# Will this change to a Trainium2 kernel pass its check?

The kernel runs 3 model parts in a row (bertb, ebf, cerebras) on the 8 cores of one Trainium2 chip. It is written with Tile and Bass and kept as a source tree under src/, which a build step joins into one file. The check builds it, runs it in the instruction-level simulator with the race detector on, and compares the outputs with a reference. The source before the change passes.

## The change

~~~diff
--- a/src/bertb/load.py
+++ b/src/bertb/load.py
@@ -8,9 +8,10 @@
     for key in ("b_q", "b_k", "b_v"):
         heads += [(key, i(key)[0:128], 128), (key + " c", i(key)[128:192], 64)]
     plain = [(key, i(key)[:], 128) for key in ("b_o", "g_a", "b_a", "b_up", "b_down", "g_m", "b_m")]
-    vec = Vectors(w, "b", w.arena.ring(7), heads + plain)
+    return Vectors(w, "b", heads + plain)
+def turn_vectors(w, vec):
+    vec.turn(w.arena.ring(7))
     vec.scaled("b_q scaled", "b_q", 2, SCALE)
-    return vec
 def start(w):
     x = w.ins["bertb_x"]
     raw = w.arena.tile("b.xn", [128, TOKENS // 128, 128 * BLOCKS])
--- a/src/cerebras/attention.py
+++ b/src/cerebras/attention.py
@@ -12,8 +12,8 @@
         lambda h, t: queries[:, h, :],
         lambda h: keys[:, h, :],
         lambda h, kt: values[:, kt, 128 * h:128 * (h + 1)],
+        lambda h, t: mask[:],
         done,
-        lambda h, t: mask[:],
     )
     return mix_t
 
--- a/src/cerebras/load.py
+++ b/src/cerebras/load.py
@@ -7,7 +7,7 @@
 def vectors(w):
     i = lambda key: w.ins["cerebras_" + key]
     keys = ("b_q", "b_k", "b_v", "g_a", "b_a", "b_o", "g_m", "b_m", "b_up", "b_down")
-    return Vectors(w, "c", w.arena.ring(7), [(key, i(key)[:], 128) for key in keys])
+    return Vectors(w, "c", [(key, i(key)[:], 128) for key in keys])
 def mask(w):
     p = np.arange(QUERIES)
     table = np.zeros((2, QUERIES, TOKENS), mybir.dt.np(BF16))
--- a/src/common/attend.py
+++ b/src/common/attend.py
@@ -1,46 +1,56 @@
-from src.common.linear import add_out, chain, copy_out
-from src.common.world import Act, Alu, Axis, BF16, F32
-def unit(w, cfg, rings, t, h, q, k, v, mix, bias=None):
-    nc, name, m, keys = w.nc, cfg.name, cfg.tile, cfg.keys
-    turn = t * cfg.heads + h
-    scores = rings["s"].tile([128, keys])
-    for lo in range(0, keys, 512):
-        hi = min(lo + 512, keys)
-        nc.tensor.matmul(scores[:m, lo:hi], q, k[:, lo:hi], start=True, stop=True)
-    stat = w.arena.tile(name + ".stat", [128, 4], F32, copy=turn % 4)
-    if bias is None:
-        source = scores[:m, :]
-        nc.vector.tensor_reduce(stat[:m, 0:1], source, Axis.X, Alu.max, negate=True)
-    else:
-        shifted = w.arena.tile(name + ".s", [128, keys], F32, copy=turn % 2)
-        source = shifted[:m, :]
-        nc.vector.tensor_tensor_reduce(source, scores[:m, :], bias, 1.0, -3.0e38, Alu.add, Alu.max, stat[:m, 1:2])
+from src.common.linear import chain, copy_out
+from src.common.world import Act, Alu, BF16, F32
+class Units:
+    def __init__(self, w, cfg, rings, q, k, v, bias, done):
+        self.w, self.cfg, self.rings = w, cfg, rings
+        self.q, self.k, self.v, self.bias, self.done = q, k, v, bias, done
+        self.p, self.pt, self.stat = {}, {}, {}
+    def tile(self, name, shape, dtype, copies, u):
+        return self.w.arena.tile(f"{self.cfg.name}.{name}", shape, dtype, copy=u % copies)
+    def scores(self, u):
+        cfg, nc, m = self.cfg, self.w.nc, self.cfg.tile
+        t, h = divmod(u, cfg.heads)
+        s = self.rings["s"].tile([128, cfg.keys])
+        for lo in range(0, cfg.keys, 512):
+            hi = min(lo + 512, cfg.keys)
+            nc.tensor.matmul(s[:m, lo:hi], self.q(h, t), self.k(h)[:, lo:hi], start=True, stop=True)
+        stat = self.stat[u] = self.tile("stat", [128, 4], F32, 4, u)
+        shifted = self.tile("s", [128, cfg.keys], F32, 2, u)
+        nc.vector.tensor_tensor_reduce(shifted[:m, :], s[:m, :], self.bias(h, t), 1.0, -3.0e38, Alu.add, Alu.max, stat[:m, 1:2])
         nc.vector.tensor_scalar(stat[:m, 0:1], stat[:m, 1:2], -1.0, None, Alu.mult)
-    p = w.arena.tile(name + ".p", [128, keys], copy=turn % 2)
-    nc.scalar.activation(p[:m, :], source, Act.Exp, bias=stat[:m, 0:1], accum_out=stat[:m, 2:3])
-    nc.vector.reciprocal(stat[:m, 3:4], stat[:m, 2:3])
-    tiles = keys // 128
-    pt = w.arena.tile(name + ".pt", [128, tiles, m], copy=turn % 2)
-    for lo in range(0, tiles, cfg.turn):
-        n = min(cfg.turn, tiles - lo)
-        turned = rings["t"].tile([128, n, m], BF16)
-        for i in range(n):
-            c = 128 * (lo + i)
-            nc.tensor.transpose(turned[:, i, :], p[:m, c:c + 128], w.identity[:m, :m])
-        copy_out(w, pt[:, lo:lo + n, :], turned[:])
-    out = rings["o"].tile([128, cfg.dim])
-    chain(nc, out[:m, :], [(pt[:, kt, :], v(kt)) for kt in range(tiles)])
-    nc.vector.tensor_scalar(mix, out[:m, :], stat[:m, 3:4], None, Alu.mult)
-def attend(w, cfg, rings, q, k, v, done, bias=None):
-    for t in range(cfg.tiles):
-        mix = w.arena.tile(cfg.name + ".mix", [128, cfg.heads * cfg.dim], copy=t % 2)
-        for h in range(cfg.heads):
-            view = mix[:cfg.tile, cfg.dim * h:cfg.dim * (h + 1)]
-            unit(w, cfg, rings, t, h, q(h, t), k(h), lambda kt: v(h, kt), view, bias and bias(h, t))
-        blocks = cfg.heads * cfg.dim // cfg.block
-        turned = rings["t"].tile([128, blocks, cfg.tile], BF16)
-        for b in range(blocks):
-            rows = mix[:cfg.tile, cfg.block * b:cfg.block * (b + 1)]
-            w.nc.tensor.transpose(turned[:cfg.block, b, :], rows, w.identity[:cfg.tile, :cfg.tile])
-        done(t, turned)
+        p = self.p[u] = self.tile("p", [128, cfg.keys], BF16, 2, u)
+        nc.scalar.activation(p[:m, :], shifted[:m, :], Act.Exp, bias=stat[:m, 0:1], accum_out=stat[:m, 2:3])
+    def turn(self, u):
+        cfg, nc, m = self.cfg, self.w.nc, self.cfg.tile
+        tiles = cfg.keys // 128
+        pt = self.pt[u] = self.tile("pt", [128, tiles, m], BF16, 2, u)
+        turned = self.rings["t"].tile([128, tiles, m], BF16)
+        for i in range(tiles):
+            nc.tensor.transpose(turned[:, i, :], self.p[u][:m, 128 * i:128 * (i + 1)], self.w.identity[:m, :m])
+        nc.vector.reciprocal(self.stat[u][:m, 3:4], self.stat[u][:m, 2:3])
+        copy_out(self.w, pt[:], turned[:])
+    def mix(self, u):
+        cfg, nc, m = self.cfg, self.w.nc, self.cfg.tile
+        t, h = divmod(u, cfg.heads)
+        if h == 0:
+            self.mixed = self.tile("mix", [128, cfg.heads * cfg.dim], BF16, 2, t)
+        out = self.rings["o"].tile([128, cfg.dim])
+        chain(nc, out[:m, :], [(self.pt[u][:, kt, :], self.v(h, kt)) for kt in range(cfg.keys // 128)])
+        nc.vector.tensor_scalar(self.mixed[:m, cfg.dim * h:cfg.dim * (h + 1)], out[:m, :], self.stat[u][:m, 3:4], None, Alu.mult)
+        if h == cfg.heads - 1:
+            blocks = cfg.heads * cfg.dim // cfg.block
+            turned = self.rings["t"].tile([128, blocks, m], BF16)
+            for b in range(blocks):
+                rows = self.mixed[:m, cfg.block * b:cfg.block * (b + 1)]
+                nc.tensor.transpose(turned[:cfg.block, b, :], rows, self.w.identity[:m, :m])
+            self.done(t, turned)
+def attend(w, cfg, rings, q, k, v, bias, done):
+    units, n = Units(w, cfg, rings, q, k, v, bias, done), cfg.tiles * cfg.heads
+    for step in range(n + 2):
+        if step < n:
+            units.scores(step)
+        if 1 <= step <= n:
+            units.turn(step - 1)
+        if step >= 2:
+            units.mix(step - 2)
 
--- a/src/common/exchange.py
+++ b/src/common/exchange.py
@@ -3,13 +3,13 @@
 from src.common.world import ALL, CORES
 POOL, SP = mybir.EngineType.Pool, mybir.EngineType.SP
 ARMS = 128
-def push(w, out, in_, **pattern):
+def push(w, out, in_, hold=False, **pattern):
     with w.tc.collective(replica_groups=ALL, shared_outs=[out], sems=1) as cc:
         (landed,) = cc.sems
         inc = cc.remote_dma_broadcast_einops(out, in_, remote_sem=landed, **pattern)
-        cc.wait_inc(landed, inc, acquire=[out])
+        cc.wait_inc(landed, inc, acquire=[out], block_collective=hold)
 def gather(w, every, mine):
-    push(w, every, mine, repeat="R p f -> S p R f")
+    push(w, every, mine, hold=True, repeat="R p f -> S p R f")
 class ToFirst:
     def __init__(self, w, every):
         self.w, self.every = w, every
--- a/src/common/vectors.py
+++ b/src/common/vectors.py
@@ -1,30 +1,28 @@
 from src.common.world import Alu, BF16, F32
 SPARE = 8
 class Vectors:
-    def __init__(self, w, name, ring, specs):
-        nc, self.first = w.nc, {}
-        rows = sum(v.shape[0] // width for _, v, width in specs)
-        self.w, self.free = w, rows
+    def __init__(self, w, name, specs):
+        self.w, self.name, self.first, self.stages = w, name, {}, []
+        rows = 0
+        for group in _groups(specs):
+            used = sum(n for *_, n in group)
+            stage = w.arena.tile(name + ".rows", [128, 128], copy=len(self.stages) % 2)
+            if any(width < 128 for _, _, width, _ in group):
+                w.nc.vector.memset(stage[:used, :], 0.0)
+            at = 0
+            for key, v, width, n in group:
+                w.nc.gpsimd.dma_start(out=stage[at:at + n, :width], in_=v.rearrange("(n p) -> n p", p=width))
+                self.first[key] = rows + at
+                at += n
+            self.stages.append((stage, rows, used))
+            rows += used
+        self.free = rows
         self.columns = w.arena.tile(name + ".vec", [128, rows + SPARE], F32)
-        base, group = 0, []
-        for spec in [*specs, None]:
-            n = spec[1].shape[0] // spec[2] if spec else 0
-            if spec is None or sum(g[3] for g in group) + n > 128:
-                used = sum(g[3] for g in group)
-                stage = w.arena.tile(name + ".rows", [128, 128], copy=base // 128 % 2)
-                if any(g[2] < 128 for g in group):
-                    nc.vector.memset(stage[:used, :], 0.0)
-                at = 0
-                for key, v, width, m in group:
-                    nc.gpsimd.dma_start(out=stage[at:at + m, :width], in_=v.rearrange("(n p) -> n p", p=width))
-                    self.first[key] = base + at
-                    at += m
-                turned = ring.tile([128, used], BF16)
-                nc.tensor.transpose(turned[:], stage[:used, :], w.identity[:used, :used])
-                nc.vector.tensor_copy(self.columns[:, base:base + used], turned[:])
-                base, group = base + used, []
-            if spec:
-                group.append((*spec, n))
+    def turn(self, ring):
+        for stage, base, used in self.stages:
+            turned = ring.tile([128, used], BF16)
+            self.w.nc.tensor.transpose(turned[:], stage[:used, :], self.w.identity[:used, :used])
+            self.w.nc.vector.tensor_copy(self.columns[:, base:base + used], turned[:])
     def scaled(self, key, source, n, factor):
         a, b = self.first[source], self.free
         self.w.nc.vector.tensor_scalar(self.columns[:, b:b + n], self.columns[:, a:a + n], factor, None, Alu.mult)
@@ -32,4 +30,14 @@
     def col(self, key, k=0, low=0, high=128):
         c = self.first[key] + k
         return self.columns[low:high, c:c + 1]
+def _groups(specs):
+    groups, used = [[]], 0
+    for key, v, width in specs:
+        n = v.shape[0] // width
+        if used + n > 128:
+            groups.append([])
+            used = 0
+        groups[-1].append((key, v, width, n))
+        used += n
+    return groups
 
--- a/src/ebf/attention.py
+++ b/src/ebf/attention.py
@@ -15,8 +15,8 @@
         lambda h, t: queries[h][:, m * t:m * (t + 1)],
         lambda h: keys[h],
         lambda h, kt: values[:, kt, 64 * h:64 * (h + 1)],
+        lambda h, t: bias[:, t, h, :],
         done,
-        lambda h, t: bias[:, t, h, :],
     )
     push(w, recv[:], mix_t[:], rearrange="R p c (S j) -> S p R c j")
     return recv
--- a/src/ebf/load.py
+++ b/src/ebf/load.py
@@ -12,7 +12,7 @@
     specs.append(("b_v", i("b_v")[:], 96))
     specs += [(key, i(key)[:], 128) for key in (*SIX, "b_in", "g_s", "b_s", "b_mup")]
     specs += [(key, i(key).rearrange("j n -> (j n)"), 128) for key in ("taps", "merge_taps")]
-    return Vectors(w, "e", w.arena.ring(7), specs)
+    return Vectors(w, "e", specs)
 def mask(w):
     table = np.ones((8, SEGMENTS, SPAN), mybir.dt.np(BF16))
     table[0, 0, :REACH] = 0
--- a/src/schedule.py
+++ b/src/schedule.py
@@ -46,6 +46,9 @@
     consts.make(w)
     b_vec = b_load.vectors(w)
     x_t = b_load.turn(w, x)
+    b_load.turn_vectors(w, b_vec)
+    e_vec = e_load.vectors(w)
+    c_vec = c_load.vectors(w)
     shifted = e_load.shifted_bias(w)
     mask = e_load.mask(w)
     causal = c_load.mask(w)
@@ -64,8 +67,8 @@
         maxima.step()
     own = b_qkv.own_tokens(w, x_t)
     recv = b_attention.attention(w, heads, b_vec, maxima)
-    e_vec = e_load.vectors(w)
-    c_vec = c_load.vectors(w)
+    e_vec.turn(w.arena.ring(2))
+    c_vec.turn(w.arena.ring(2))
     x1 = b_proj.proj(w, recv, own, b_vec)
     w.table(GELU)
     w.stream.advance("b.up")
@@ -78,9 +81,9 @@
     x = y[:, :, 64:160]
     w.stream.advance("e.in")
     mine, every = e_hand_in.start(w, x)
-    sent = b_out.send(w, y)
     ha, hg = e_hand_in.finish(w, mine, every, e_vec)
     w.stream.advance("e.qkv")
+    sent = b_out.send(w, y)
     q, k, v = e_qkv.qkv(w, ha, e_vec)
     w.stream.advance("e.att")
     recv = e_attention.attention(w, q, k, v, w.stream["e.bias"], e_vec)
~~~

## Review

The diff moves e_load.vectors and c_load.vectors ahead of shifted_bias in src/schedule.py, moves b_out.send behind the advance to "e.qkv", and splits the turns from the loads: the b vectors turn through ring 7, the e and c vectors through ring 2. What is the whole order of steps in src/schedule.py around these moves, and what runs between the loads and the turns?

~~~text
$ cat -n src/schedule.py | sed -n '30,109p'
30	from src.ebf import plan as e_plan
31	from src.ebf import proj as e_proj
32	from src.ebf import qkv as e_qkv
33	from src.ebf.config import MERGE_TAPS, NEAR, SEGMENTS, TAPS, WIDE
34	PE, ACT, DVE = mybir.EngineType.PE, mybir.EngineType.Activation, mybir.EngineType.DVE
35	def run(tc, ins, outs):
36	    with ExitStack() as stack:
37	        w = World(tc, ins, outs)
38	        w.arena = Arena(w, stack, [*consts.ITEMS, *b_plan.ITEMS, *e_plan.ITEMS, *c_plan.ITEMS])
39	        w.stream = Stream(w, [*b_plan.LOADS, *e_plan.LOADS, *c_plan.LOADS])
40	        with tc.manual_schedule(engines={PE, ACT, DVE}):
41	            layers(w)
42	def layers(w):
43	    x = b_load.start(w)
44	    w.table(EXP)
45	    w.stream.advance("b.in")
46	    consts.make(w)
47	    b_vec = b_load.vectors(w)
48	    x_t = b_load.turn(w, x)
49	    shifted = e_load.shifted_bias(w)
50	    mask = e_load.mask(w)
51	    causal = c_load.mask(w)
52	    w.stream.advance("b.qkv")
53	    e_load.position_bias(w, shifted)
54	    w.stream.advance("b.qkv 2")
55	    heads = b_qkv.Heads(w, x_t, b_vec)
56	    heads.keys(0)
57	    heads.queries(0)
58	    maxima = b_attention.Maxima(w, heads)
59	    for part in (heads.keys, heads.queries):
60	        part(1)
61	        maxima.step()
62	    for t in range(KEY_TILES):
63	        heads.values(t)
64	        maxima.step()
65	    own = b_qkv.own_tokens(w, x_t)
66	    recv = b_attention.attention(w, heads, b_vec, maxima)
67	    e_vec = e_load.vectors(w)
68	    c_vec = c_load.vectors(w)
69	    x1 = b_proj.proj(w, recv, own, b_vec)
70	    w.table(GELU)
71	    w.stream.advance("b.up")
72	    diag = e_load.diagonals(w, e_vec, "e.diag", "taps", TAPS)
73	    hid = b_ffn.up(w, x1, b_vec)
74	    w.table(EXP)
75	    w.stream.advance("b.down")
76	    diag3 = e_load.diagonals(w, e_vec, "e.diag3", "merge_taps", MERGE_TAPS)
77	    y = b_ffn.down(w, hid, x1, b_vec)
78	    x = y[:, :, 64:160]
79	    w.stream.advance("e.in")
80	    mine, every = e_hand_in.start(w, x)
81	    sent = b_out.send(w, y)
82	    ha, hg = e_hand_in.finish(w, mine, every, e_vec)
83	    w.stream.advance("e.qkv")
84	    q, k, v = e_qkv.qkv(w, ha, e_vec)
85	    w.stream.advance("e.att")
86	    recv = e_attention.attention(w, q, k, v, w.stream["e.bias"], e_vec)
87	    w.table(GELU)
88	    w.stream.advance("e.gate")
89	    b_out.store(w, sent)
90	    pair = w.arena.tile("e.pair", [128, WIDE, SEGMENTS, NEAR])
91	    e_gate.gate(w, hg, diag, mask, e_vec, pair)
92	    w.stream.advance("e.proj")
93	    e_proj.proj(w, recv, mask, e_vec, pair)
94	    w.stream.advance("e.merge")
95	    x2 = e_merge.merge(w, pair, diag3, x, e_vec)
96	    w.stream.advance("e.mlp")
97	    y1 = e_mlp.mlp(w, x2, e_vec)
98	    w.table(EXP)
99	    h, xb = c_hand_in.hand_in(w, y1[:, :, 0:32], c_vec)
100	    sent = e_out.send(w, y1)
101	    q, k, v = c_qkv.qkv(w, h, c_vec)
102	    mix_t = c_attention.attention(w, q, k, v, causal, c_vec)
103	    e_out.store(w, sent)
104	    every, x1b = c_proj.proj(w, mix_t, xb, c_vec)
105	    w.table(GELU)
106	    hid = c_ffn.up(w, every, c_vec)
107	    y2 = c_ffn.down(w, hid, x1b)
108	    c_out.store(w, y2)
~~~

src/schedule.py lines 40 to 108 gave the order: PE, ACT and DVE follow program order, and the e and c vectors now load before line 49's shifted bias. The change keeps the e and c row stages alive over bertb qkv. How does Arena, constructed at line 38, place tiles, copies and rings, and what orders the reuse of bytes?

~~~text
$ cat -n src/common/arena.py | sed -n '1,80p'
1	from dataclasses import dataclass
2	from src.common.steps import index
3	from src.common.world import BF16, F32
4	SBUF_BYTES = 206 * 1024
5	BANK = 2048
6	ALIGN = 64
7	@dataclass
8	class Item:
9	    name: str
10	    size: int
11	    first: str
12	    last: str
13	    copies: int = 1
14	    offset: int = -1
15	    def bytes(self):
16	        return -(-self.size // ALIGN) * ALIGN * self.copies
17	    def meets(self, other):
18	        return index(self.first) <= index(other.last) and index(other.first) <= index(self.last)
19	def layout(items):
20	    placed = []
21	    for item in sorted(items, key=lambda i: (-i.bytes(), index(i.first))):
22	        at = 0
23	        for other in sorted((o for o in placed if o.meets(item)), key=lambda o: o.offset):
24	            if at + item.bytes() <= other.offset:
25	                break
26	            at = max(at, other.offset + other.bytes())
27	        item.offset = at
28	        assert at + item.bytes() <= SBUF_BYTES, f"no room for {item.name}: {at + item.bytes()}"
29	        placed.append(item)
30	    return {item.name: item for item in placed}
31	class Arena:
32	    def __init__(self, world, stack, items):
33	        self.items = layout(items)
34	        assert len(self.items) == len(items)
35	        self.pool = stack.enter_context(world.tc.sbuf_pool(name="arena", bufs=1))
36	        self.banks = stack.enter_context(world.tc.psum_pool(name="banks", bufs=1))
37	        self.made = 0
38	    def tile(self, name, shape, dtype=BF16, copy=0):
39	        item = self.items[name]
40	        size = 4 if dtype == F32 else 2
41	        for n in shape[1:]:
42	            size *= n
43	        assert size <= item.size and copy < item.copies, (name, size, item.size)
44	        self.made += 1
45	        step = -(-item.size // ALIGN) * ALIGN
46	        return self.pool.tile(shape, dtype, offset=item.offset + copy * step, name=f"{name.replace('.', '_')}_{self.made}")
47	    def ring(self, *starts):
48	        return Ring(self, starts)
49	class Ring:
50	    def __init__(self, arena, starts):
51	        self.arena, self.starts, self.turn = arena, starts, 0
52	    def tile(self, shape, dtype=F32):
53	        start = self.starts[self.turn % len(self.starts)]
54	        self.turn += 1
55	        self.arena.made += 1
56	        return self.arena.banks.tile(shape, dtype, offset=start * BANK, name=f"bank{start}_{self.arena.made}")
~~~

src/common/arena.py lines 17 to 29 place items by the first and last step they declare, and line 46 gives each copy a fixed offset; nothing read yet shows how reuse waits. Since stages are now held until turn, the declared life and copy count matter. What steps and copies do the rows, vec, stat, s, p and pt items declare in the plans?

~~~text
$ grep -rnE 'Item\(|rows"|\.vec"|\.stat"|\.s"|\.p"|\.pt"|\.mix"|"(b|e|c)\.vectors|^STEPS|index\(' src
src/ebf/plan.py:15:    Item("e.rows", 256, "b.in", "b.proj", 2),
src/ebf/plan.py:16:    Item("e.vec", 1024, "b.in", "e.mlp"),
src/ebf/plan.py:17:    Item("e.mask", 240, "b.in", "e.proj"),
src/ebf/plan.py:18:    Item("e.diag", 21504, "b.up", "e.gate"),
src/ebf/plan.py:19:    Item("e.diag3", 9216, "b.down", "e.merge"),
src/ebf/plan.py:20:    Item("e.bias", 18432, "b.qkv", "e.att"),
src/ebf/plan.py:21:    Item("e.mine", 1152, "e.in", "e.in"),
src/ebf/plan.py:22:    Item("e1.sq", 1152, "e.in", "e.in"),
src/ebf/plan.py:23:    Item("e1.rstd", 384, "e.in", "e.in"),
src/ebf/plan.py:24:    Item("e.every", 9216, "b.down", "e.in"),
src/ebf/plan.py:25:    Item("e.ha", 9240, "e.in", "e.qkv"),
src/ebf/plan.py:26:    Item("e.halo", 288, "e.in", "e.in"),
src/ebf/plan.py:27:    Item("e.hg", 1440, "e.in", "e.gate"),
src/ebf/plan.py:28:    Item("e.q", 816, "e.qkv", "e.att", 3),
src/ebf/plan.py:29:    Item("e.k", 1536, "e.qkv", "e.att", 3),
src/ebf/plan.py:30:    Item("e.v", 2304, "e.qkv", "e.att"),
src/ebf/plan.py:31:    Item("e.s", 3072, "e.att", "e.att", 2),
src/ebf/plan.py:32:    Item("e.p", 1536, "e.att", "e.att", 2),
src/ebf/plan.py:33:    Item("e.pt", 1224, "e.att", "e.att", 2),
src/ebf/plan.py:34:    Item("e.stat", 16, "e.att", "e.att", 4),
src/ebf/plan.py:35:    Item("e.mix", 384, "e.att", "e.att", 2),
src/ebf/plan.py:36:    Item("e.mixT", 1632, "e.att", "e.proj"),
src/ebf/plan.py:37:    Item("e.recv", 1632, "e.att", "e.proj"),
src/ebf/plan.py:38:    Item("e.both", 2880, "e.gate", "e.gate", 2),
src/ebf/plan.py:39:    Item("e2.sq", 2880, "e.gate", "e.gate"),
src/ebf/plan.py:40:    Item("e2.rstd", 480, "e.gate", "e.gate"),
src/ebf/plan.py:41:    Item("e.prod", 2448, "e.gate", "e.gate"),
src/ebf/plan.py:42:    Item("e.pair", 2448, "e.gate", "e.merge"),
src/ebf/plan.py:43:    Item("e.merged", 2304, "e.merge", "e.merge"),
src/ebf/plan.py:44:    Item("e.x2", 1152, "e.merge", "e.mlp"),
src/ebf/plan.py:45:    Item("e.h2", 1152, "e.mlp", "e.mlp"),
src/ebf/plan.py:46:    Item("e3.sq", 1152, "e.mlp", "e.mlp"),
src/ebf/plan.py:47:    Item("e3.rstd", 384, "e.mlp", "e.mlp"),
src/ebf/plan.py:48:    Item("e.hid", 2304, "e.mlp", "e.mlp"),
src/ebf/plan.py:49:    Item("e.y", 1152, "e.mlp", "c.proj"),
src/ebf/plan.py:50:    Item("e.all", 12288, "c.in", "c.att"),
src/ebf/load.py:28:    padded = nc.dram_tensor("e_bias_rows", [3, n + 2], BF16)
src/ebf/load.py:30:    zero = w.arena.tile("e.rows", [128, 128])
src/common/arena.py:18:        return index(self.first) <= index(other.last) and index(other.first) <= index(self.last)
src/common/arena.py:21:    for item in sorted(items, key=lambda i: (-i.bytes(), index(i.first))):
(112 lines in all)
~~~

The grep in src/ shows e.rows at src/ebf/plan.py line 15 with two copies from b.in to b.proj, and src/ebf/load.py line 30 taking e.rows copy 0 as a zero tile. The moved loads may now hold that copy. Which engine writes and reads this zero tile, and which specs fill the stages?

~~~text
$ cat -n src/ebf/load.py | sed -n '1,60p'
1	import numpy as np
2	from concourse import bass, mybir
3	from src.common.vectors import Vectors
4	from src.common.world import Alu, BF16, at
5	from src.ebf.config import PIECE, REACH, SEGMENTS, SPAN, TOKENS, WIDE
6	SIX = ("g_a", "b_a", "b_o", "g_g", "b_g", "b_out", "b_merge", "g_m", "b_m", "b_mdown")
7	def vectors(w):
8	    i = lambda key: w.ins["ebf_" + key]
9	    specs = []
10	    for key in ("b_q", "b_k"):
11	        specs += [(key + "ab", i(key)[0:128], 128), (key + "c", i(key)[128:192], 64)]
12	    specs.append(("b_v", i("b_v")[:], 96))
13	    specs += [(key, i(key)[:], 128) for key in (*SIX, "b_in", "g_s", "b_s", "b_mup")]
14	    specs += [(key, i(key).rearrange("j n -> (j n)"), 128) for key in ("taps", "merge_taps")]
15	    return Vectors(w, "e", w.arena.ring(7), specs)
16	def mask(w):
17	    table = np.ones((8, SEGMENTS, SPAN), mybir.dt.np(BF16))
18	    table[0, 0, :REACH] = 0
19	    table[7, SEGMENTS - 1, -REACH:] = 0
20	    source = w.nc.inline_tensor(table.reshape(8, SEGMENTS * SPAN), name="e_mask_table")
21	    out = w.arena.tile("e.mask", [128, SEGMENTS * SPAN])
22	    row = source[at(w.rank(w.nc.gpsimd), 1), :].flatten()
23	    w.nc.gpsimd.dma_start(out=out[:], in_=row.partition_broadcast(128))
24	    return out
25	def shifted_bias(w):
26	    nc = w.nc
27	    n = 2 * TOKENS - 1
28	    padded = nc.dram_tensor("e_bias_rows", [3, n + 2], BF16)
29	    shifted = nc.dram_tensor("e_bias_shifted", [3, n + 2 - PIECE], BF16)
30	    zero = w.arena.tile("e.rows", [128, 128])
31	    nc.vector.memset(zero[:3, :2], 0.0)
32	    nc.gpsimd.dma_start(out=padded[:, 0:n + 2:n + 1], in_=zero[:3, 0:2])
33	    nc.gpsimd.dma_start(out=padded[:, 1:n + 1], in_=w.ins["ebf_pos_bias"][:, :])
34	    nc.gpsimd.dma_start(out=shifted[:, :], in_=padded[:, at(PIECE - w.half(nc.gpsimd) * PIECE, n + 2 - PIECE)])
35	    return shifted
36	def _rows(shifted, x, n):
37	    return bass.AP(tensor=shifted[0:1, x:x + 1].tensor, offset=x, ap=[[1, n], [shifted.shape[1], 3], [1, TOKENS]])
38	def position_bias(w, shifted):
39	    out, copies = w.arena.tile("e.bias", [102, 4, 3, TOKENS]), []
40	    for r in range(8):
41	        for s in range(SEGMENTS):
42	            low = 51 * (r % 2) + PIECE * s
43	            x = 753 - PIECE - 256 * s - 32 * r
44	            n = PIECE - 1
45	            copies.append((out[low:low + n, r // 2, :, :], _rows(shifted, x, n)))
46	            copies.append((out[low + n:low + n + 1, r // 2, :, :], _rows(shifted, x + n, 1)))
47	    w.stream.put("e.bias", out, copies)
48	def diagonals(w, vec, name, key, taps):
49	    out = w.arena.tile(name, [128, taps * WIDE, 128])
50	    for n in range(taps * WIDE):
51	        w.nc.vector.tensor_scalar(out[:, n, :], w.identity[:], vec.col(key, n), None, Alu.mult)
52	    return out
~~~

src/ebf/load.py lines 30 to 32: shifted_bias takes e.rows copy 0, DVE clears zero[:3, :2] and a gpsimd DMA reads it, now before e_vec.turn reads its stage at that offset. The zero tile and an e stage of copy 0 share an offset. How do the docs say a tile with a given offset waits for, or releases, an older overlapping tile?

~~~text
$ grep -rnE 'overlap|release|stale|explicit offset|offset=|deadlock|cycle' docs
(library or docs, not printed)
~~~

The docs grep did not settle it; docs/SKILL.md line 167 merely links pool.tile with an offset to tiles that are never live together. Line 46 of src/common/arena.py passes the offset to the pool. Which file and lines in lib/concourse define tile with an offset, and how is an older overlapping tile released or awaited?

~~~text
$ grep -rnE 'offset: (int|Optional)|overlapping (live )?tile|tiles? (that )?overlap|[Oo]verlapped by|wait.*release|TileRelease|released tile|deadlock|Deadlock' lib/concourse
(library or docs, not printed)
~~~

That grep pointed to lib/concourse/tile_rust.pyi line 128 for a tile's offset and to lib/concourse/tile_scheduler.py lines 119 to 146 for the deadlock exception. What does the pool's tile at an offset promise about a new tile on the bytes of an older one that is still used later in program order?

~~~text
$ cat -n lib/concourse/tile_rust.pyi | sed -n '112,190p'
(library or docs, not printed)
~~~

lib/concourse/tile_rust.pyi lines 112 to 129 showed just the signature, so what becomes of an older tile is still open. docs/SKILL.md line 167 referred to pool.tile with an offset. Which page and lines of the docs describe that placement and a tile used after a later tile took its bytes?

~~~text
$ grep -rnE 'offset=N|offset=.*tile|tile.*offset=|same bytes|shares? bytes|later tile|older tile|earlier tile|last use|DeadlockException' docs
(library or docs, not printed)
~~~

The docs grep pointed to docs/trainium-docs/programming-models/02-tile.md lines 48 to 64, where a first write waits for the users of earlier overlapping tiles. The e.rows case has the old stage used after the new tile's first write. What does that page say happens to such a use?

~~~text
$ cat -n docs/trainium-docs/programming-models/02-tile.md | sed -n '44,72p'
(library or docs, not printed)
~~~

Line 48 of that page showed that a tile's first write is held until earlier-written tiles sharing its bytes have been used for the last time; lines 62 to 63 did not name this case. So DVE's memset of zero would wait for PE's transpose in e_vec.turn. Which PE work of src/bertb, issued before that turn by src/schedule.py, needs later DVE results, and which rings does it use?

~~~text
$ grep -rnE 'nc\.(vector|tensor|scalar)\.|ring\(|copy_out|chain\(|add_out|attend\(|push\(|gather\(' src/bertb
src/bertb/proj.py:13:            w.nc.vector.scalar_tensor_tensor(z[:, m, :], out[:, i, :], vec.col("b_o", m), own[:, m, :], Alu.add, Alu.add)
src/bertb/proj.py:17:    project(w, w.arena.ring(0, 1), BLOCKS, OWN, pairs, done)
src/bertb/proj.py:18:    normalize(w, "b1", w.arena.ring(2, 3), z[:], z[:])
src/bertb/attention.py:6:        self.w, self.heads, self.ring = w, heads, w.arena.ring(0, 1, 2)
src/bertb/attention.py:21:        nc.tensor.matmul(s[:], self.heads.q[h][:, 128 * t:128 * (t + 1)], self.heads.k[h][:, a:b], start=True, stop=True)
src/bertb/attention.py:22:        nc.vector.tensor_reduce(self.low[:, c:c + 1], s[:], Axis.X, Alu.max, negate=True)
src/bertb/attention.py:24:            nc.vector.tensor_reduce(self.top[:, t:t + 1], self.low[:], Axis.X, Alu.min)
src/bertb/attention.py:31:            nc.tensor.transpose(row[:, 128 * t:128 * (t + 1)], self.top[:, t:t + 1], self.w.identity[:])
src/bertb/attention.py:32:        nc.vector.tensor_copy(self.heads.q[h][DIM:DIM + 1, :], row[:])
src/bertb/attention.py:41:        nc.tensor.matmul(s[:, i, :320], heads.k[h][:, 128 * kt:128 * (kt + 1)], heads.q[h][:, 320 * i:320 * (i + 1)], start=True, stop=True)
src/bertb/attention.py:43:    nc.scalar.activation(p[:].rearrange("p (i q) -> p i q", i=2), s[:, :, :320], Act.Exp)
src/bertb/attention.py:47:        w.nc.tensor.matmul(out[:, t, :], p[:, 128 * t:128 * (t + 1)], heads.v[:, kt, h, :],
src/bertb/attention.py:51:    w.nc.vector.reciprocal(recip[:], out[:, :, DIM])
src/bertb/attention.py:53:    w.nc.vector.tensor_tensor(mix[:, :, DIM * h:DIM * (h + 1)], out[:, :, :DIM], wide, Alu.mult)
src/bertb/attention.py:56:    turned = w.arena.ring(0).tile([128, HALF], BF16) if part == 0 else w.arena.ring(1).tile([128, HALF], BF16)
src/bertb/attention.py:58:        w.nc.tensor.transpose(turned[:n, 128 * t:128 * (t + 1)], mix[:, t, lo:hi], w.identity[:])
src/bertb/attention.py:60:    w.nc.vector.tensor_scalar(out[:], turned[:n, :], vec.col("b_v", part, 0, n), None, Alu.add)
src/bertb/attention.py:62:    push(w, recv[:], out[:], rearrange="R p (S j) -> S p R j")
src/bertb/attention.py:65:    ring = w.arena.ring(3, 5)
src/bertb/attention.py:70:        out = w.arena.ring(7).tile([128, QUERY_TILES, DIM + 1])
src/bertb/ffn.py:10:            w.nc.scalar.activation(hid[:, m, :], out[:, i, :], Act.Gelu_apprx_tanh, bias=vec.col("b_up", m))
src/bertb/ffn.py:12:    project(w, w.arena.ring(0, 1, 2, 3), HIDDEN_BLOCKS, OWN, pairs, done)
src/bertb/ffn.py:20:            w.nc.vector.scalar_tensor_tensor(z[:, m, :], out[:, i, :], vec.col("b_down", m), x1[:, m, :], Alu.add, Alu.add)
src/bertb/ffn.py:22:    project(w, w.arena.ring(4, 5), BLOCKS, OWN, pairs, done)
src/bertb/ffn.py:23:    normalize(w, "b2", w.arena.ring(6, 7), z[:], z[:])
src/bertb/load.py:2:from src.common.linear import copy_out
src/bertb/load.py:11:    vec = Vectors(w, "b", w.arena.ring(7), heads + plain)
src/bertb/load.py:23:    ring = w.arena.ring(0, 1, 2, 3)
src/bertb/load.py:27:            w.nc.tensor.transpose(turned[:, k, :], raw[:, t, 128 * k:128 * (k + 1)], w.identity[:])
src/bertb/load.py:28:        copy_out(w, x_t[:, :, 128 * t:128 * (t + 1)], turned[:])
src/bertb/qkv.py:9:        self.ring = w.arena.ring(3, 4, 5, 6, 7)
src/bertb/qkv.py:23:            chain(nc, out[:hi - lo, :], [(w_k[:, k, lo:hi], self.x_t[:, k, a:b]) for k in range(BLOCKS)])
src/bertb/qkv.py:26:                nc.scalar.activation(self.k[h][:DIM, a:b], out[rows, :], Act.Identity, bias=self.vec.col("b_k", part, DIM * n, DIM * n + DIM))
src/bertb/qkv.py:34:            chain(nc, out[:hi - lo, :], [(w_q[:, k, lo:hi], view(k)) for k in range(BLOCKS)])
src/bertb/qkv.py:37:                nc.scalar.activation(self.q[h][:DIM, 80 * r:80 * r + 320], out[rows, :], Act.Identity,
src/bertb/qkv.py:41:        chain(self.w.nc, out[:], [(self.x_t[:, k, 128 * t:128 * (t + 1)], self.w.stream["b.wv"][:, k, :]) for k in range(BLOCKS)])
src/bertb/qkv.py:42:        self.w.nc.scalar.activation(self.v[:, t, :, :DIM], out[:].rearrange("p (h d) -> p h d", h=HEADS), Act.Identity)
src/bertb/qkv.py:48:        w.nc.vector.tensor_copy(own[:, k, :].rearrange("p (s i) -> p s i", s=SEGMENTS), mine)
src/bertb/out.py:9:        to_rows(w, w.arena.ring(0, 1), every[:, 0, :], [y[:, k, lo:hi] for k in range(BLOCKS)])
~~~

The grep showed DVE writing mix at src/bertb/attention.py line 53 and PE transposing mix at line 58, and bank rings 0, 1, 2, 3, 5 and 7 in that file. What does attention call before it returns, so that PE passes it ahead of e_vec.turn, and is bank 2 free for the turns then?

~~~text
$ cat -n src/bertb/attention.py | sed -n '1,80p'
1	from src.bertb.config import CHUNKS, DIM, HALF, HEADS, KEY_TILES, QUERY_TILES
2	from src.common.exchange import push
3	from src.common.world import Act, Alu, Axis, BF16, F32
4	class Maxima:
5	    def __init__(self, w, heads):
6	        self.w, self.heads, self.ring = w, heads, w.arena.ring(0, 1, 2)
7	        self.todo = [(h, t, c) for h in range(HEADS) for t in range(QUERY_TILES) for c in range(len(CHUNKS))]
8	        self.rows = 0
9	        self.unit = 0
10	    def step(self):
11	        if not self.todo:
12	            return
13	        nc, (h, t, c) = self.w.nc, self.todo.pop(0)
14	        a, b = CHUNKS[c]
15	        if c == 0:
16	            self.low = self.w.arena.tile("b.low", [128, len(CHUNKS)], F32, copy=self.unit % 4)
17	            self.unit += 1
18	            if t == 0:
19	                self.top = self.w.arena.tile("b.top", [128, QUERY_TILES], copy=h)
20	        s = self.ring.tile([128, b - a])
21	        nc.tensor.matmul(s[:], self.heads.q[h][:, 128 * t:128 * (t + 1)], self.heads.k[h][:, a:b], start=True, stop=True)
22	        nc.vector.tensor_reduce(self.low[:, c:c + 1], s[:], Axis.X, Alu.max, negate=True)
23	        if c == len(CHUNKS) - 1:
24	            nc.vector.tensor_reduce(self.top[:, t:t + 1], self.low[:], Axis.X, Alu.min)
25	            if t == QUERY_TILES - 1:
26	                self._row(h)
27	    def _row(self, h):
28	        nc = self.w.nc
29	        row = self.ring.tile([1, HALF], BF16)
30	        for t in range(QUERY_TILES):
31	            nc.tensor.transpose(row[:, 128 * t:128 * (t + 1)], self.top[:, t:t + 1], self.w.identity[:])
32	        nc.vector.tensor_copy(self.heads.q[h][DIM:DIM + 1, :], row[:])
33	        self.rows += 1
34	    def head(self, h):
35	        while self.rows <= h:
36	            self.step()
37	def weigh(w, heads, ring, h, kt, turn):
38	    nc = w.nc
39	    s = ring.tile([128, 2, 512])
40	    for i in range(2):
41	        nc.tensor.matmul(s[:, i, :320], heads.k[h][:, 128 * kt:128 * (kt + 1)], heads.q[h][:, 320 * i:320 * (i + 1)], start=True, stop=True)
42	    p = w.arena.tile("b.pt", [128, HALF], copy=turn % 3)
43	    nc.scalar.activation(p[:].rearrange("p (i q) -> p i q", i=2), s[:, :, :320], Act.Exp)
44	    return p
45	def mix_in(w, heads, out, p, h, kt):
46	    for t in range(QUERY_TILES):
47	        w.nc.tensor.matmul(out[:, t, :], p[:, 128 * t:128 * (t + 1)], heads.v[:, kt, h, :],
48	                           start=kt == 0 and t == 0, stop=kt == KEY_TILES - 1, skip_group_check=True)
49	def divide(w, out, mix, h):
50	    recip = w.arena.tile("b.recip", [128, QUERY_TILES], F32, copy=h % 2)
51	    w.nc.vector.reciprocal(recip[:], out[:, :, DIM])
52	    wide = recip[:, :, None].broadcast_to([128, QUERY_TILES, DIM])
53	    w.nc.vector.tensor_tensor(mix[:, :, DIM * h:DIM * (h + 1)], out[:, :, :DIM], wide, Alu.mult)
54	def send(w, mix, part, lo, hi, vec):
55	    n = hi - lo
56	    turned = w.arena.ring(0).tile([128, HALF], BF16) if part == 0 else w.arena.ring(1).tile([128, HALF], BF16)
57	    for t in range(QUERY_TILES):
58	        w.nc.tensor.transpose(turned[:n, 128 * t:128 * (t + 1)], mix[:, t, lo:hi], w.identity[:])
59	    out = w.arena.tile("b.mixT", [n, HALF], copy=part)
60	    w.nc.vector.tensor_scalar(out[:], turned[:n, :], vec.col("b_v", part, 0, n), None, Alu.add)
61	    recv = w.arena.tile("b.recv", [n, 8, HALF // 8], copy=part)
62	    push(w, recv[:], out[:], rearrange="R p (S j) -> S p R j")
63	    return recv
64	def attention(w, heads, vec, maxima):
65	    ring = w.arena.ring(3, 5)
66	    mix = w.arena.tile("b.mix", [128, QUERY_TILES, HEADS * DIM])
67	    received = []
68	    for h in range(HEADS):
69	        maxima.head(h)
70	        out = w.arena.ring(7).tile([128, QUERY_TILES, DIM + 1])
71	        before = None
72	        for kt in range(KEY_TILES):
73	            p = weigh(w, heads, ring, h, kt, KEY_TILES * h + kt)
74	            maxima.step()
75	            if kt % 2:
76	                maxima.step()
77	            if before is not None:
78	                mix_in(w, heads, out, before, h, kt - 1)
79	            before = p
80	        mix_in(w, heads, out, before, h, KEY_TILES - 1)
~~~

Lines 64 to 69 with 7 to 36 of src/bertb/attention.py show the whole of Maxima before e_vec.turn, with PE transposing top at line 31 after DVE's reduce at line 24; the lines read do not prove bank 2 free. Does manual_schedule in the docs hold PE and DVE to the program's order?

~~~text
$ grep -rnE manual_schedule docs/trainium-docs/programming-models/02-tile.md
(library or docs, not printed)
~~~

Line 184 of that page answered yes: inside manual_schedule each listed engine issues in written order, and Tile still adds every wait the data needs. On e.rows this closes a ring of waits between DVE and PE. The number of e stages, bank 2, the hold on gather and the later b_out.send stay open. Does the check stop on that ring?

## Verdict

1. The change splits Vectors: the e and c stages load early, while their turn, which reads them on PE, stays behind b_attention.attention. 2. Before, each e.rows stage was transposed inside Vectors, after shifted_bias had used e.rows copy 0 (src/schedule.py 49 and 67; src/ebf/load.py 30). 3. Now e_load.vectors precedes shifted_bias. Its first stage is copy 0, memset on DVE because specs have widths 64 and 96 (src/ebf/load.py 11-12). The zero tile takes the same offset (src/common/arena.py 46), and DVE clears it at line 31. 4. By 02-tile.md line 48 that write waits for the stage's last use, the PE transpose in e_vec.turn. 5. PE and DVE follow written order (src/schedule.py 40; 02-tile.md 184). Ahead of that transpose PE must transpose top (src/bertb/attention.py 31, reached through maxima.head at 69), which DVE fills at line 24, behind the waiting memset. The ring closes: memset, turn, top transpose, top reduction, memset. This risk weighs most, and it fires. 6. Layout lives do not help: src/ebf/plan.py 15 keeps e.rows from b.in to b.proj, but both tiles are the same item and copy. 7. Open: a possible third e stage, likely a deadlock as well; bank 2 during the turns; block_collective on gather and the moved b_out.send; the new order inside attend. None was closed, and each weighs less than step 5.

Forecast: deadlock.

## The check

~~~text
tile_stack_bertb_ebf_cerebras.py: 41 modules, 1311 lines
E   concourse.bass_interp.DeadlockException: Deadlock detected!
E   Tile c_wk_386_3094 (needed by I-4560, InstRemoteWaitInc from src/common/stream.py:46) is waiting for a slot of tag 'offset=92160 bytes=9216 bufs=1 align_bytes=32' of pool 'arena' (bufs=1); live tiles on the bytes of that tag's free slots: e_win_38_391.
E   Tile c_wq_387_3101 (needed by I-4565, InstRemoteWaitInc from src/common/stream.py:46) is waiting for a slot of tag 'offset=101376 bytes=9216 bufs=1 align_bytes=32' of pool 'arena' (bufs=1); live tiles on the bytes of that tag's free slots: e_win_38_391.
E   Tile c_wdown_393_3188 (needed by I-4585, InstRemoteWaitInc from src/common/stream.py:46) is waiting for a slot of tag 'offset=73728 bytes=18432 bufs=1 align_bytes=32' of pool 'arena' (bufs=1); live tiles on the bytes of that tag's free slots: e_win_38_391.
E   Tile b_recv_180_1000 (needed by I-1002, InstRemoteDMABroadcastHostgenTriggerAnt from src/common/exchange.py:7) is waiting for a slot of tag 'offset=116992 bytes=1280 bufs=1 align_bytes=32' of pool 'arena' (bufs=1); live tiles on the bytes of that tag's free slots: b_xT_10_154.
E   Tile e_wout_228_1488 (needed by I-4540, InstRemoteWaitInc from src/common/stream.py:46) is waiting for a slot of tag 'offset=0 bytes=18432 bufs=1 align_bytes=32' of pool 'arena' (bufs=1); live tiles on the bytes of that tag's free slots: b_wup_32_298.
E   Tile e_rows_27_276 (needed by I-277, InstMemset from src/ebf/load.py:31) is waiting for a slot of tag 'offset=180928 bytes=256 bufs=1 align_bytes=32' of pool 'arena' (bufs=1); all of that tag's slots are held by e_rows_22_239.
E   Tile e_wo_217_1218 (needed by I-4535, InstRemoteWaitInc from src/common/stream.py:46) is waiting for a slot of tag 'offset=150528 bytes=12288 bufs=1 align_bytes=32' of pool 'arena' (bufs=1); live tiles on the bytes of that tag's free slots: b_k_42_404, b_k_43_405, b_k_44_406, b_woc_31_293.
E   Tile bank0_64_534 (needed by I-535, InstMatmult from src/bertb/attention.py:21) is waiting for a slot of tag 'offset=0 bytes=2048 bufs=1 align_bytes=32' of pool 'banks' (bufs=1); all of that tag's slots are held by bank0_56_491.
E   Tile e_ha_244_1743 (needed by I-1744, InstMemset from src/ebf/hand_in.py:14) is waiting for a slot of tag 'offset=36864 bytes=9248 bufs=1 align_bytes=32' of pool 'arena' (bufs=1); live tiles on the bytes of that tag's free slots: b_wdown_33_308.
E   Tile e_q_252_2089 (needed by I-2095, InstMemset from src/ebf/qkv.py:15) is waiting for a slot of tag 'offset=53312 bytes=832 bufs=1 align_bytes=32' of pool 'arena' (bufs=1); live tiles on the bytes of that tag's free slots: b_wdown_33_308.
E   Tile e_q_253_2090 (needed by I-2096, InstMemset from src/ebf/qkv.py:15) is waiting for a slot of tag 'offset=54144 bytes=832 bufs=1 align_bytes=32' of pool 'arena' (bufs=1); live tiles on the bytes of that tag's free slots: b_wdown_33_308.
E   Tile e_q_254_2091 (needed by I-2097, InstMemset from src/ebf/qkv.py:15) is waiting for a slot of tag 'offset=54976 bytes=832 bufs=1 align_bytes=32' of pool 'arena' (bufs=1); live tiles on the bytes of that tag's free slots: b_wdown_33_308.
E   Tile e_k_255_2092 (needed by I-2098, InstMemset from src/ebf/qkv.py:15) is waiting for a slot of tag 'offset=46144 bytes=1536 bufs=1 align_bytes=32' of pool 'arena' (bufs=1); live tiles on the bytes of that tag's free slots: b_wdown_33_308.
E   Tile e_k_256_2093 (needed by I-2099, InstMemset from src/ebf/qkv.py:15) is waiting for a slot of tag 'offset=47680 bytes=1536 bufs=1 align_bytes=32' of pool 'arena' (bufs=1); live tiles on the bytes of that tag's free slots: b_wdown_33_308.
E   Tile e_k_257_2094 (needed by I-2100, InstMemset from src/ebf/qkv.py:15) is waiting for a slot of tag 'offset=49216 bytes=1536 bufs=1 align_bytes=32' of pool 'arena' (bufs=1); live tiles on the bytes of that tag's free slots: b_wdown_33_308.
E   If the tiles on a line above must be live at the same time, raise bufs= for their tag or give some of them another tag.
E   If tiles on the same bytes must be live at the same time, give one of them other bytes, for example with offset= or a larger ring window.
Core 0 deadlocked waiting for tile slot c_wk_386_3094 (space=SB, bytes=1179648, tag=Some("offset=92160 bytes=9216 bufs=1 align_bytes=32_arena_95")) in I-4560
Core 0 deadlocked waiting for tile slot c_wq_387_3101 (space=SB, bytes=1179648, tag=Some("offset=101376 bytes=9216 bufs=1 align_bytes=32_arena_95")) in I-4565
Core 0 deadlocked waiting for tile slot c_wdown_393_3188 (space=SB, bytes=2359296, tag=Some("offset=73728 bytes=18432 bufs=1 align_bytes=32_arena_95")) in I-4585
Core 0 deadlocked waiting for tile slot b_recv_180_1000 (space=SB, bytes=163840, tag=Some("offset=116992 bytes=1280 bufs=1 align_bytes=32_arena_95")) in I-1002
Core 0 deadlocked waiting for tile slot e_wout_228_1488 (space=SB, bytes=2359296, tag=Some("offset=0 bytes=18432 bufs=1 align_bytes=32_arena_95")) in I-4540
Core 0 deadlocked waiting for tile slot e_rows_27_276 (space=SB, bytes=32768, tag=Some("offset=180928 bytes=256 bufs=1 align_bytes=32_arena_95")) in I-277
Core 0 deadlocked waiting for tile slot e_wo_217_1218 (space=SB, bytes=1572864, tag=Some("offset=150528 bytes=12288 bufs=1 align_bytes=32_arena_95")) in I-4535
Core 0 deadlocked waiting for tile slot bank0_64_534 (space=PSUM, bytes=262144, tag=Some("offset=0 bytes=2048 bufs=1 align_bytes=32_banks_98")) in I-535
Core 0 deadlocked waiting for tile slot e_ha_244_1743 (space=SB, bytes=1183744, tag=Some("offset=36864 bytes=9248 bufs=1 align_bytes=32_arena_95")) in I-1744
Core 0 deadlocked waiting for tile slot e_q_252_2089 (space=SB, bytes=106496, tag=Some("offset=53312 bytes=832 bufs=1 align_bytes=32_arena_95")) in I-2095
Core 0 deadlocked waiting for tile slot e_q_253_2090 (space=SB, bytes=106496, tag=Some("offset=54144 bytes=832 bufs=1 align_bytes=32_arena_95")) in I-2096
Core 0 deadlocked waiting for tile slot e_q_254_2091 (space=SB, bytes=106496, tag=Some("offset=54976 bytes=832 bufs=1 align_bytes=32_arena_95")) in I-2097
Core 0 deadlocked waiting for tile slot e_k_255_2092 (space=SB, bytes=196608, tag=Some("offset=46144 bytes=1536 bufs=1 align_bytes=32_arena_95")) in I-2098
Core 0 deadlocked waiting for tile slot e_k_256_2093 (space=SB, bytes=196608, tag=Some("offset=47680 bytes=1536 bufs=1 align_bytes=32_arena_95")) in I-2099
Core 0 deadlocked waiting for tile slot e_k_257_2094 (space=SB, bytes=196608, tag=Some("offset=49216 bytes=1536 bufs=1 align_bytes=32_arena_95")) in I-2100
(cores stuck: [0]; every core's waits and its program are in check.log)
1 failed
~~~

## Finding the cause

The check stopped at the build: e_rows_27_276, the memset of src/ebf/load.py line 31, waits for the slot held by e_rows_22_239, as in the ring traced before. Loading after shifted_bias would reverse the two tiles. Over which steps do the rows and vec items of the three layers live, and how many copies exist?

~~~text
$ grep -rnE '\.rows"|\.vec"|c\.mask"|causal"' src
src/ebf/plan.py:15:    Item("e.rows", 256, "b.in", "b.proj", 2),
src/ebf/plan.py:16:    Item("e.vec", 1024, "b.in", "e.mlp"),
src/ebf/load.py:30:    zero = w.arena.tile("e.rows", [128, 128])
src/common/vectors.py:9:            stage = w.arena.tile(name + ".rows", [128, 128], copy=len(self.stages) % 2)
src/common/vectors.py:20:        self.columns = w.arena.tile(name + ".vec", [128, rows + SPARE], F32)
src/cerebras/plan.py:12:    Item("c.rows", 256, "b.in", "b.proj", 2),
src/cerebras/plan.py:13:    Item("c.vec", 512, "b.in", "c.down"),
src/cerebras/plan.py:14:    Item("c.mask", 512, "b.in", "c.att"),
src/cerebras/load.py:18:    out = w.arena.tile("c.mask", [QUERIES, TOKENS])
src/bertb/plan.py:13:    Item("b.rows", 256, "b.in", "b.in", 2),
src/bertb/plan.py:14:    Item("b.vec", 512, "b.in", "e.in"),
~~~

The stuck tile and its holder are both e.rows tiles, and the diff moved the holder's load in src/schedule.py. What is the exact order of lines between b_load.turn and heads in the changed file?

~~~text
$ cat -n src/schedule.py | sed -n '42,90p'
42	def layers(w):
43	    x = b_load.start(w)
44	    w.table(EXP)
45	    w.stream.advance("b.in")
46	    consts.make(w)
47	    b_vec = b_load.vectors(w)
48	    x_t = b_load.turn(w, x)
49	    b_load.turn_vectors(w, b_vec)
50	    e_vec = e_load.vectors(w)
51	    c_vec = c_load.vectors(w)
52	    shifted = e_load.shifted_bias(w)
53	    mask = e_load.mask(w)
54	    causal = c_load.mask(w)
55	    w.stream.advance("b.qkv")
56	    e_load.position_bias(w, shifted)
57	    w.stream.advance("b.qkv 2")
58	    heads = b_qkv.Heads(w, x_t, b_vec)
59	    heads.keys(0)
60	    heads.queries(0)
61	    maxima = b_attention.Maxima(w, heads)
62	    for part in (heads.keys, heads.queries):
63	        part(1)
64	        maxima.step()
65	    for t in range(KEY_TILES):
66	        heads.values(t)
67	        maxima.step()
68	    own = b_qkv.own_tokens(w, x_t)
69	    recv = b_attention.attention(w, heads, b_vec, maxima)
70	    e_vec.turn(w.arena.ring(2))
71	    c_vec.turn(w.arena.ring(2))
72	    x1 = b_proj.proj(w, recv, own, b_vec)
73	    w.table(GELU)
74	    w.stream.advance("b.up")
75	    diag = e_load.diagonals(w, e_vec, "e.diag", "taps", TAPS)
76	    hid = b_ffn.up(w, x1, b_vec)
77	    w.table(EXP)
78	    w.stream.advance("b.down")
79	    diag3 = e_load.diagonals(w, e_vec, "e.diag3", "merge_taps", MERGE_TAPS)
80	    y = b_ffn.down(w, hid, x1, b_vec)
81	    x = y[:, :, 64:160]
82	    w.stream.advance("e.in")
83	    mine, every = e_hand_in.start(w, x)
84	    ha, hg = e_hand_in.finish(w, mine, every, e_vec)
85	    w.stream.advance("e.qkv")
86	    sent = b_out.send(w, y)
87	    q, k, v = e_qkv.qkv(w, ha, e_vec)
88	    w.stream.advance("e.att")
89	    recv = e_attention.attention(w, q, k, v, w.stream["e.bias"], e_vec)
90	    w.table(GELU)
~~~

The e.rows and c.rows items each hold two copies from b.in to b.proj, and schedule lines 50 to 52 show the loads just before shifted_bias, so a reversal is possible. The diff also moves b_out.send behind e_hand_in.finish, left open before. Until which steps do the bertb output and its gathered rows keep their bytes?

~~~text
$ cat -n src/bertb/plan.py | sed -n '1,60p'
1	from src.common.arena import Item
2	from src.common.stream import Load
3	LOADS = [
4	    Load("b.wk", "bertb_w_k", 768, 192, "b.in", "b.qkv"),
5	    Load("b.wq", "bertb_w_q", 768, 192, "b.in", "b.qkv"),
6	    Load("b.wv", "bertb_w_v", 768, 192, "b.in", "b.qkv"),
7	    Load("b.woab", "bertb_w_o", 768, 768, "b.qkv", "b.proj", rows=128, group=192),
8	    Load("b.woc", "bertb_w_o", 768, 768, "b.qkv", "b.proj", rows=64, group=192, low=128),
9	    Load("b.wup", "bertb_w_up", 768, 3072, "b.qkv", "b.up"),
10	    Load("b.wdown", "bertb_w_down", 3072, 768, "b.qkv", "b.down"),
11	]
12	ITEMS = [load.item() for load in LOADS] + [
13	    Item("b.rows", 256, "b.in", "b.in", 2),
14	    Item("b.vec", 512, "b.in", "e.in"),
15	    Item("b.xn", 15360, "b.in", "b.in"),
16	    Item("b.xT", 15360, "b.in", "b.qkv"),
17	    Item("b.own", 1920, "b.qkv", "b.proj"),
18	    Item("b.q", 1280, "b.qkv", "b.att", 3),
19	    Item("b.k", 2560, "b.qkv", "b.att", 3),
20	    Item("b.v", 3900, "b.qkv", "b.att"),
21	    Item("b.low", 12, "b.qkv", "b.att", 4),
22	    Item("b.top", 10, "b.qkv", "b.att", 3),
23	    Item("b.pt", 1280, "b.att", "b.att", 3),
24	    Item("b.recip", 20, "b.att", "b.att", 2),
25	    Item("b.mix", 1920, "b.att", "b.att"),
26	    Item("b.mixT", 1280, "b.att", "b.proj", 2),
27	    Item("b.recv", 1280, "b.att", "b.proj", 2),
28	    Item("b.z", 1920, "b.proj", "b.proj"),
29	    Item("b1.sq", 1920, "b.proj", "b.proj"),
30	    Item("b1.rstd", 640, "b.proj", "b.proj"),
31	    Item("b.x1", 1920, "b.proj", "b.down"),
32	    Item("b.hid", 7680, "b.up", "b.down"),
33	    Item("b.z2", 1920, "b.down", "b.down"),
34	    Item("b2.sq", 1920, "b.down", "b.down"),
35	    Item("b2.rstd", 640, "b.down", "b.down"),
36	    Item("b.y", 1920, "b.down", "e.mlp"),
37	    Item("b.allA", 12288, "e.in", "e.gate"),
38	    Item("b.allB", 12288, "e.in", "e.gate"),
39	]
~~~

The e.rows ring is understood, yet Vectors now reads its stages later, which the new build order must still allow. The number of stages follows from the vectors' lengths and the grouping in the changed file. How does the changed Vectors pick a copy, and does any line touch a stage after turn?

~~~text
$ cat -n src/common/vectors.py | sed -n '1,45p'
1	from src.common.world import Alu, BF16, F32
2	SPARE = 8
3	class Vectors:
4	    def __init__(self, w, name, specs):
5	        self.w, self.name, self.first, self.stages = w, name, {}, []
6	        rows = 0
7	        for group in _groups(specs):
8	            used = sum(n for *_, n in group)
9	            stage = w.arena.tile(name + ".rows", [128, 128], copy=len(self.stages) % 2)
10	            if any(width < 128 for _, _, width, _ in group):
11	                w.nc.vector.memset(stage[:used, :], 0.0)
12	            at = 0
13	            for key, v, width, n in group:
14	                w.nc.gpsimd.dma_start(out=stage[at:at + n, :width], in_=v.rearrange("(n p) -> n p", p=width))
15	                self.first[key] = rows + at
16	                at += n
17	            self.stages.append((stage, rows, used))
18	            rows += used
19	        self.free = rows
20	        self.columns = w.arena.tile(name + ".vec", [128, rows + SPARE], F32)
21	    def turn(self, ring):
22	        for stage, base, used in self.stages:
23	            turned = ring.tile([128, used], BF16)
24	            self.w.nc.tensor.transpose(turned[:], stage[:used, :], self.w.identity[:used, :used])
25	            self.w.nc.vector.tensor_copy(self.columns[:, base:base + used], turned[:])
26	    def scaled(self, key, source, n, factor):
27	        a, b = self.first[source], self.free
28	        self.w.nc.vector.tensor_scalar(self.columns[:, b:b + n], self.columns[:, a:a + n], factor, None, Alu.mult)
29	        self.first[key], self.free = b, b + n
30	    def col(self, key, k=0, low=0, high=128):
31	        c = self.first[key] + k
32	        return self.columns[low:high, c:c + 1]
33	def _groups(specs):
34	    groups, used = [[]], 0
35	    for key, v, width in specs:
36	        n = v.shape[0] // width
37	        if used + n > 128:
38	            groups.append([])
39	            used = 0
40	        groups[-1].append((key, v, width, n))
41	        used += n
42	    return groups
~~~

The life of b.y runs to e.mlp and the b.allA and b.allB items run from e.in to e.gate, so the later b_out.send keeps declared bytes; Vectors touches a stage in turn and not after. The patch issues shifted_bias ahead of both loads. Does the kernel then build and pass?

The message names e_rows_27_276, the memset at src/ebf/load.py line 31, waiting for the slot held by e_rows_22_239. The holder is the first e stage of src/common/vectors.py line 9, copy 0, and the zero tile of src/ebf/load.py line 30 is copy 0 too. The stage's last use is PE's transpose in e_vec.turn, src/schedule.py line 70. PE first has to pass attention, line 69, whose top transposes need DVE, and DVE stands at that memset. The change set it off by putting e_load.vectors, line 50, ahead of shifted_bias, line 52. With shifted_bias first, the zero tile ends with its DMA read, and the stage's memset waits for that read.

~~~diff
--- a/src/schedule.py
+++ b/src/schedule.py
@@ -47,9 +47,9 @@
     b_vec = b_load.vectors(w)
     x_t = b_load.turn(w, x)
     b_load.turn_vectors(w, b_vec)
+    shifted = e_load.shifted_bias(w)
     e_vec = e_load.vectors(w)
     c_vec = c_load.vectors(w)
-    shifted = e_load.shifted_bias(w)
     mask = e_load.mask(w)
     causal = c_load.mask(w)
     w.stream.advance("b.qkv")
~~~

The build likely finds no ring of waits on e.rows, since the zero tile is finished before the e stages take its bytes. The kernel likely passes on 8 cores; the gather's new hold and the reordered attention units have not been proved on lines read.

~~~text
tile_stack_bertb_ebf_cerebras.py: 41 modules, 1311 lines
Relative error of output 0 in the simulator: 5.174e-03
Relative error of output 1 in the simulator: 7.061e-03
Relative error of output 2 in the simulator: 7.553e-03
1 passed
~~~

The fix was run again with one part left out at a time (lines of the changed kernel):
- src/schedule.py:50: needed; without it: E   NameError: name 'shifted' is not defined
- src/schedule.py:52: needed; without it: E   ValueError: Tensor name 'e_bias_rows' already used (TensorDebugInfo(tensor_name='e_bias_rows', format='NC', shape=VecI64([3, 1537])))

## Why

The change calls e_load.vectors before shifted_bias, so an e stage holds e.rows copy 0 until e_vec.turn, written after bertb's attention. shifted_bias takes the same copy, and its DVE memset (src/ebf/load.py line 31) waits for that stage: the build stopped with e_rows_27_276 waiting for the slot held by e_rows_22_239. In the same message PE's matmul at src/bertb/attention.py line 21, written before the turn, waits for bank0_56_491; DVE's reduce at line 22 is written behind the memset. The message does not print the whole ring. With shifted_bias ahead of both loads the check passed; no run put it ahead of the e load alone. In these runs, the kernel passed with shifted_bias ahead of e_load.vectors, and deadlocked when an e stage took e.rows copy 0 first and was turned after attention.

Read before the verdict: src/schedule.py:30-109, src/common/arena.py:1-80, src/ebf/load.py:1-60, lib/concourse/tile_rust.pyi:112-190, docs/trainium-docs/programming-models/02-tile.md:44-72, src/bertb/attention.py:1-80.
